# Will this change to a Trainium2 kernel pass its check?

The kernel runs 3 model parts in a row (unet, mamba780, pythia1b) on the 8 cores of one Trainium2 chip. It is written with Tile and Bass and kept as a source tree under src/, which a build step joins into one file. The check builds it, runs it in the instruction-level simulator with the race detector on, and compares the outputs with a reference. The source before the change passes.

## The change

~~~diff
--- a/src/unet/conv.py
+++ b/src/unet/conv.py
@@ -1,21 +1,21 @@
 from src.common import exchange, groupnorm
 from src.unet import share
 from src.unet.config import B2, B3, C1, C2, EPS, G2, G3
-BANKS = (0, 1, 2, 3, 4)
+BANKS = ((5, 6, 7, 0, 1), (2, 3, 4, 5, 6))
 def taps(t):
     return [8 * j + t if t < 8 else 3 * t + j for j in range(3)]
 def bias(kit, out, row, cols, width, **flags):
     ones = kit.m["ones"][0 : row.shape[0], 0:1].to_broadcast([row.shape[0], width])
     return kit.nc.tensor.matmul(out, row[:, cols], ones, **flags)
-def part(kit, w, row, ps, lo, hi, tiles, residual, ready=None):
+def part(kit, w, row, ps, lo, hi, tiles, residual, silu=None):
     nc, m, s = kit.nc, kit.m, kit.s
-    if ready is not None:
-        nc.tensor.wait_ge(s.act, ready)
     if tiles[0] == 0:
+        if silu is not None:
+            nc.tensor.wait_ge(s.act, silu + 1)
         bias(kit, ps, row, slice(0, 128), hi - lo, start=True, stop=False)
     for t in tiles:
-        if ready is not None:
-            nc.tensor.wait_ge(s.act, ready + t)
+        if silu is not None:
+            nc.tensor.wait_ge(s.act, silu + share.chunk(t))
         for j, slot in enumerate(taps(t)):
             stop = t == 9 and j == 2 and not residual
             mm = nc.tensor.matmul(ps, w[:, slot, 0:128], m["hp"][:, t, lo + j : hi + j], start=False, stop=stop)
@@ -24,19 +24,18 @@
             a, z = max(lo, 128 * b), min(hi, 128 * b + 128)
             mm = nc.tensor.matmul(ps[:, a - lo : z - lo], m["xo"][:, b, 0:128], m["identb"][:, a % 128 : a % 128 + z - a], start=False, stop=z == hi)
     return mm
-def rest(kit, n, w, ready):
+def rest(kit, w, ps, silu):
     nc, m, s = kit.nc, kit.m, kit.s
     i = 0
     for t in range(10):
-        nc.tensor.wait_ge(s.act, ready + t)
+        nc.tensor.wait_ge(s.act, silu + share.chunk(t))
         for j, slot in enumerate(taps(t)):
             g = slice(32 * (i % 4), 32 * (i % 4) + 32)
-            mm = nc.tensor.matmul(kit.ps[BANKS[1]][g], w[:, slot, 128:160], m["hp"][:, t, j : j + 512], start=i < 4, stop=i >= 26)
+            mm = nc.tensor.matmul(ps[g], w[:, slot, 128:160], m["hp"][:, t, j : j + 512], start=i < 4, stop=i >= 26)
             i += 1
     mm.then_inc(s.pe)
-def total(kit, row, residual):
+def total(kit, row, out, residual):
     nc, m, s = kit.nc, kit.m, kit.s
-    out = kit.ps[BANKS[3]][0:32]
     nc.tensor.matmul(out, m["sel4"], m["rp"], start=True, stop=False)
     for b in range(4 if residual else 0):
         nc.tensor.matmul(out[:, 128 * b : 128 * b + 128], m["xo"][:, b, 128:160], m["identb"], start=False, stop=False)
@@ -46,54 +45,62 @@
     v, pe, a, g = nc.vector, nc.tensor, nc.scalar, nc.gpsimd
     w, row = m[name], m[name.replace("c", "crow")]
     (_, cut), _ = share.parts(rnd)
-    p0, p1, rem = kit.ps[BANKS[0]][:, 0:cut], kit.ps[BANKS[2]][:, 0 : 512 - cut], kit.ps[BANKS[3]][0:32]
+    banks = [kit.ps[i] for i in BANKS[rnd - 1]]
+    p0, p1, rem = banks[0][:, 0:cut], banks[2][:, 0 : 512 - cut], banks[3][0:32]
     pe.wait_ge(s.par[1], 112)
     for i in range(7):
         pe.wait_ge(s.ring[(load + i) % 8], 16 * ((load + i) // 8 + 1))
-    part(kit, w, row, p0, 0, cut, range(10), residual, n.act - 19).then_inc(s.pe)
-    rest(kit, n, w, n.act - 9)
+    part(kit, w, row, p0, 0, cut, range(10), residual, n.act - 8).then_inc(s.pe)
+    rest(kit, w, banks[1], n.act - 4)
     part(kit, w, row, p1, cut, 512, range(4), residual)
     pe.wait_ge(s.dve, n.dve + 3)
-    total(kit, row, residual)
+    total(kit, row, rem, residual)
     part(kit, w, row, p1, cut, 512, range(4, 10), residual).then_inc(s.pe)
     v.wait_ge(s.sent, n.sent)
     v.wait_ge(s.pe, n.pe + 1)
     v.tensor_copy(m["hs"][:, 0:cut], p0).then_inc(s.dve)
     v.bn_stats(m["bn"][:, 0, 0:6], p0).then_inc(s.dve)
     v.wait_ge(s.pe, n.pe + 2)
-    v.tensor_copy(m["rp"], kit.ps[BANKS[1]]).then_inc(s.dve)
+    v.tensor_copy(m["rp"], banks[1]).then_inc(s.dve)
     v.wait_ge(s.pe, n.pe + 3)
     v.tensor_copy(m["hr"], rem).then_inc(s.dve)
     v.bn_stats(m["bn"][0:32, 1, 0:6], rem).then_inc(s.dve)
     at = groupnorm.moments(kit, n._replace(dve=n.dve + 5), 1, 1).dve
     g.wait_ge(s.credit[0], 16 * rnd)
+    g.wait_ge(s.dve, n.dve + 1)
+    exchange.send(kit, 0, m["G"][:, 0:8, 0:cut], m["hs"][:, 0:cut])
     g.wait_ge(s.dve, n.dve + 4)
-    share.raw(kit, rnd, 0)
+    exchange.send_rem(kit, 0, m["G"][:, :, 0:cut], m["hr"][:, 0:cut])
+    exchange.send_rem(kit, 1, m["G"][:, :, cut:512], m["hr"][:, cut:512])
     a.wait_ge(s.sent, n.sent)
     a.wait_ge(s.pe, n.pe + 4)
     a.copy(m["hs"][:, cut:512], p1).then_inc(s.act)
     g.wait_ge(s.act, n.act + 1)
-    share.raw(kit, rnd, 1)
+    exchange.send(kit, 1, m["G"][:, 0:8, cut:512], m["hs"][:, cut:512])
     v.wait_ge(s.act, n.act + 1)
     v.bn_stats(m["bn"][:, 0, 6:12], m["hs"][:, cut:512]).then_inc(s.dve)
     n = groupnorm.moments(kit, n._replace(pe=n.pe + 4, act=n.act + 1, dve=at + 1, sent=n.sent + 96), 0, 2)
     gain, shift = ((G2, B2), (G3, B3))[rnd - 1]
-    n = groupnorm.affine(kit, n, m["pc"][:, gain], m["pc"][:, shift], m["aff"][:, rnd], kit.ps[BANKS[4]], EPS)
+    n = groupnorm.affine(kit, n, m["pc"][:, gain], m["pc"][:, shift], m["aff"][:, rnd], banks[4], EPS)
     g.wait_ge(s.dve, n.dve)
     share.affine(kit, rnd)
     return n._replace(sent=n.sent + 48)
+def gathered(kit):
+    return lambda t: kit.m["G"][:, t]
 def first(kit, n):
     n = run(kit, n, 1, "c1", C1, False)
-    n = share.activate(kit, n, 1)
-    kit.nc.gpsimd.wait_ge(kit.s.act, n.act)
+    n = share.normalize(kit, n, 1, gathered(kit))
+    n = share.silu(kit, n, 1)
+    kit.nc.gpsimd.wait_ge(kit.s.dve, n.dve)
     exchange.grant(kit, 0, [kit.m["G"]])
     return n
 def second(kit, n):
     nc, m, s = kit.nc, kit.m, kit.s
     n = run(kit, n, 2, "c2", C2, True)
     (_, cut), _ = share.parts(2)
+    banks = [kit.ps[i] for i in BANKS[1]]
     nc.scalar.wait_ge(s.dve, n.dve)
-    for dst, ps in ((m["x2"][:, 0:cut], kit.ps[BANKS[0]][:, 0:cut]), (m["x2"][:, cut:512], kit.ps[BANKS[2]][:, 0 : 512 - cut]), (m["x2r"], kit.ps[BANKS[3]][0:32])):
+    for dst, ps in ((m["x2"][:, 0:cut], banks[0][:, 0:cut]), (m["x2"][:, cut:512], banks[2][:, 0 : 512 - cut]), (m["x2r"], banks[3][0:32])):
         nc.scalar.copy(dst, ps).then_inc(s.act)
-    return share.normalize(kit, n._replace(act=n.act + 3), 2)
+    return share.normalize(kit, n._replace(act=n.act + 3), 2, gathered(kit))
 
--- a/src/unet/intake.py
+++ b/src/unet/intake.py
@@ -5,7 +5,7 @@
 def own(kit, n):
     nc, m, s = kit.nc, kit.m, kit.s
     v = nc.vector
-    main, rem = kit.psb(4)[:, 0:512], kit.psb(5)[0:32, 0:512]
+    main, rem = kit.psb(5)[:, 0:512], kit.psb(6)[0:32, 0:512]
     for ap in (m["mv"], m["hp"][:, :, 0:1], m["hp"][:, :, 513:514]):
         v.memset(ap, 0.0).then_inc(s.dve)
     nc.tensor.wait_ge(s.pool, consts.IDENT)
@@ -29,22 +29,19 @@
         cols = m["xn"].rearrange("p b (r k) -> p b r k", k=160)[:, :, :, 128 + 16 * a : 144 + 16 * a]
         g.tensor_copy(m["xr"][:, a].rearrange("p b (r k) -> p b r k", k=16), cols).then_inc(s.pool)
     return n._replace(pool=n.pool + 2)
-def turn(kit, n, rem):
+def spot(kit, t):
+    return kit.psb(t // 2)[:, 512 * (t % 2) : 512 * (t % 2) + 512]
+def turn(kit, n, tiles, rem):
     nc, m, s = kit.nc, kit.m, kit.s
-    for t in range(10):
-        ps = kit.psb(t % 4)[:, 0:512]
+    for t in tiles:
         nc.tensor.wait_ge(s.ring[X + min(t // 2, 3)], 16)
-        if t >= 4:
-            nc.tensor.wait_ge(s.act, n.act + t - 3)
-        if t >= 8:
+        if t == 8:
             nc.tensor.wait_ge(s.pool, rem)
         for b in range(4):
             x = m["xn"][:, b, 160 * t : 160 * t + 128] if t < 8 else m["xr"][:, t - 8, b]
-            mm = nc.tensor.transpose(ps[:, 128 * b : 128 * b + 128], x, m["identb"])
-        mm.then_inc(s.pe)
-        nc.scalar.wait_ge(s.pe, n.pe + t + 1)
-        nc.scalar.copy(m["G"][:, t], ps).then_inc(s.act)
-    return n._replace(pe=n.pe + 10, act=n.act + 10)
+            mm = nc.tensor.transpose(spot(kit, t)[:, 128 * b : 128 * b + 128], x, m["identb"])
+    mm.then_inc(s.pe)
+    return n._replace(pe=n.pe + 1)
 def parameters(kit, n):
     nc, m, s = kit.nc, kit.m, kit.s
     v, k = nc.vector, len(PARAMS)
@@ -77,14 +74,17 @@
     rem = n.pool
     n = own(kit, n)
     n = parameters(kit, n)
+    n = turn(kit, n, range(6), rem)
     nc.tensor.wait_ge(s.pool, consts.GROUPS)
-    n = groupnorm.affine(kit, n, m["pc"][:, G1], m["pc"][:, B1], m["aff"][:, 0], kit.ps[6], EPS)
+    n = groupnorm.affine(kit, n, m["pc"][:, G1], m["pc"][:, B1], m["aff"][:, 0], kit.ps[7][:, 256:264], EPS)
     g.wait_ge(s.dve, n.dve)
     share.affine(kit, 0)
-    n = turn(kit, n._replace(sent=n.sent + 48), rem)
+    n = turn(kit, n._replace(sent=n.sent + 48), range(6, 10), rem)
     n = head_parameters(kit, n)
-    n = share.activate(kit, n, 0)
-    g.wait_ge(s.act, n.act)
+    nc.vector.wait_ge(s.pe, n.pe)
+    n = share.normalize(kit, n, 0, lambda t: spot(kit, t))
+    n = share.silu(kit, n, 0)
+    g.wait_ge(s.dve, n.dve)
     exchange.grant(kit, 0, [m["G"]])
     return n
 
--- a/src/unet/plan.py
+++ b/src/unet/plan.py
@@ -4,7 +4,7 @@
 ROWS = [
     ("c1", 0, (128, 30, 160), BF16, U_IN, U_C1),
     ("c2", 9600, (128, 30, 160), BF16, U_IN, U_C2),
-    ("G", 19200, (128, 10, 512), BF16, U_IN, U_QKV),
+    ("G", 19200, (128, 10, 512), BF16, U_C1, U_QKV),
     ("wq", 30720, (128, 10, 256), BF16, U_IN, U_QKV),
     ("wk", 35840, (128, 10, 256), BF16, U_IN, U_QKV),
     ("wv", 40960, (128, 10, 256), BF16, U_IN, U_QKV),
--- a/src/unet/share.py
+++ b/src/unet/share.py
@@ -1,34 +1,31 @@
 from src.common import exchange
 from src.common.kit import ACT, ALU
 from src.unet.config import SPLIT
+CHUNKS = (0, 2, 4, 7, 10)
 def parts(rnd):
     return (0, SPLIT[rnd]), (SPLIT[rnd], 512)
+def chunk(t):
+    return 1 + (t >= 2) + (t >= 4) + (t >= 7)
 def affine(kit, rnd):
     aff, dst = kit.m["aff"][:, rnd], kit.m["AF"][:, rnd]
     exchange.send(kit, 2, dst[:, 0:8], aff[:, 0])
     exchange.send_rem(kit, 2, dst, aff[0:32, 1])
-def raw(kit, rnd, i):
-    lo, hi = parts(rnd)[i]
-    exchange.send(kit, i, kit.m["G"][:, 0:8, lo:hi], kit.m["hs"][:, lo:hi])
-    exchange.send_rem(kit, i, kit.m["G"][:, :, lo:hi], kit.m["hr"][:, lo:hi])
-def activate(kit, n, rnd):
-    a, m, s = kit.nc.scalar, kit.m, kit.s
-    af = m["AF"][:, rnd]
-    a.wait_ge(s.act, n.act)
-    a.wait_ge(s.recv[2], 48 * (rnd + 1))
-    for i, (lo, hi) in enumerate(parts(rnd)):
-        if rnd:
-            a.wait_ge(s.recv[i], 48 * rnd)
-        for t in range(10):
-            a.activation(m["hp"][:, t, 1 + lo : 1 + hi], m["G"][:, t, lo:hi], ACT.Silu, bias=af[:, t, 1:2], scale=af[:, t, 0:1]).then_inc(s.act)
-    return n._replace(act=n.act + 20)
-def normalize(kit, n, rnd):
+def normalize(kit, n, rnd, source):
     v, m, s = kit.nc.vector, kit.m, kit.s
     af = m["AF"][:, rnd]
     v.wait_ge(s.recv[2], 48 * (rnd + 1))
     for i, (lo, hi) in enumerate(parts(rnd)):
-        v.wait_ge(s.recv[i], 48 * rnd)
+        if rnd:
+            v.wait_ge(s.recv[i], 48 * rnd)
         for t in range(10):
-            v.tensor_scalar(m["hp"][:, t, 1 + lo : 1 + hi], m["G"][:, t, lo:hi], af[:, t, 0:1], af[:, t, 1:2], ALU.mult, ALU.add).then_inc(s.dve)
+            v.tensor_scalar(m["hp"][:, t, 1 + lo : 1 + hi], source(t)[:, lo:hi], af[:, t, 0:1], af[:, t, 1:2], ALU.mult, ALU.add).then_inc(s.dve)
     return n._replace(dve=n.dve + 20)
+def silu(kit, n, rnd):
+    a, m, s = kit.nc.scalar, kit.m, kit.s
+    for i, (lo, hi) in enumerate(parts(rnd)):
+        for c in range(4):
+            a.wait_ge(s.dve, n.dve - 20 + 10 * i + CHUNKS[c + 1])
+            tiles = m["hp"][:, CHUNKS[c] : CHUNKS[c + 1], 1 + lo : 1 + hi]
+            a.activation(tiles, tiles, ACT.Silu).then_inc(s.act)
+    return n._replace(act=n.act + 8)
 
--- a/src/unet/weights.py
+++ b/src/unet/weights.py
@@ -10,16 +10,19 @@
 def begin(kit):
     nc, m, ins, q = kit.nc, kit.m, kit.ins, kit.nc.scalar
     x = ins["unet_x"].rearrange("(b p) c -> p b c", p=128)
-    stream.issue(kit, X, [(m["xn"][:, :, 320 * i : 320 * i + 320], x[:, :, 320 * i : 320 * i + 320]) for i in range(4)], q)
-    stream.issue(kit, XO, [(m["xo"], x[:, :, bass.ds(kit.core["sync"] * 160, 160)])])
     row = lambda name: ins["unet_" + name] if len(ins["unet_" + name].shape) == 2 else ins["unet_" + name].unsqueeze(0)
+    loads = [(m["xn"][:, :, 320 * i : 320 * i + 320], x[:, :, 320 * i : 320 * i + 320]) for i in range(4)]
+    at = stream.issue(kit, X, loads[:2], q)
     for i, name in enumerate(PARAMS):
         q.dma_start(out=m["urow"][i : i + 1], in_=row(name)).then_inc(kit.s.par[0], 16)
+    stream.issue(kit, at, loads[2:], q)
+    stream.issue(kit, XO, [(m["xo"], x[:, :, bass.ds(kit.core["sync"] * 160, 160)])])
     for name, dst, i in ROWS:
-        q.dma_start(out=m[dst][i : i + 1], in_=row(name)).then_inc(kit.s.par[1], 16)
+        nc.sync.dma_start(out=m[dst][i : i + 1], in_=row(name)).then_inc(kit.s.par[1], 16)
     for i, name in enumerate(HEAD_PARAMS):
         vec = ins["unet_" + name].rearrange("(t k) -> t k", k=128)
-        q.dma_start(out=m["hrow"][10 * i : 10 * i + 10], in_=vec).then_inc(kit.s.par[1], 16)
+        nc.sync.dma_start(out=m["hrow"][10 * i : 10 * i + 10], in_=vec).then_inc(kit.s.par[1], 16)
+    stream.hold(kit, kit.s.ring[X + 2], 16)
 def conv(kit, name, at):
     src = kit.ins["unet_w_" + name].rearrange("j k c -> (j k) c")
     return stream.issue(kit, at, by_tiles(kit.m[name], src, 3))
~~~

## Review

The diff moves PSUM banks, the G tile's lifetime, the silu split between vector and scalar, and the DMA queues. Which files does src/ hold, so that the definitions the change touches can be located?

~~~text
$ wc -l src/*
    1 src/NAME
  206 src/build.py
   23 src/common/arena.py
   44 src/common/consts.py
   16 src/common/exchange.py
   34 src/common/groupnorm.py
   35 src/common/kit.py
    3 src/common/params.py
   13 src/common/stream.py
   10 src/main.py
   12 src/mamba/config.py
   17 src/mamba/handover.py
   22 src/mamba/out.py
   54 src/mamba/plan.py
   38 src/mamba/prenorm.py
   49 src/mamba/proj.py
   66 src/mamba/ssd.py
   40 src/mamba/weights.py
   62 src/pythia/attn.py
    9 src/pythia/cache.py
   19 src/pythia/config.py
   29 src/pythia/ffn.py
   22 src/pythia/final.py
   34 src/pythia/norm.py
   40 src/pythia/plan.py
   32 src/pythia/weights.py
   52 src/schedule.py
  167 src/unet/attn.py
   16 src/unet/config.py
   98 src/unet/conv.py
   89 src/unet/intake.py
   47 src/unet/output.py
   43 src/unet/plan.py
   33 src/unet/share.py
   41 src/unet/weights.py
 1516 total
~~~

The listing showed the files of src/, with src/unet/intake.py at 89 lines and src/unet/conv.py at 98. In what order does src/unet/intake.py issue its work, and which semaphores does each step raise and wait for?

~~~text
$ cat -n src/unet/intake.py | sed -n '1,80p'
1	from concourse import bass
2	from src.common import consts, exchange, groupnorm, params
3	from src.unet import share
4	from src.unet.config import B1, EPS, G1, HEAD_PARAMS, PARAMS, X, XO
5	def own(kit, n):
6	    nc, m, s = kit.nc, kit.m, kit.s
7	    v = nc.vector
8	    main, rem = kit.psb(4)[:, 0:512], kit.psb(5)[0:32, 0:512]
9	    for ap in (m["mv"], m["hp"][:, :, 0:1], m["hp"][:, :, 513:514]):
10	        v.memset(ap, 0.0).then_inc(s.dve)
11	    nc.tensor.wait_ge(s.pool, consts.IDENT)
12	    nc.tensor.wait_ge(s.ring[XO], 16)
13	    for lo, hi, ps in ((128, 160, rem), (0, 128, main)):
14	        for b in range(4):
15	            mm = nc.tensor.transpose(ps[:, 128 * b : 128 * b + 128], m["xo"][:, b, lo:hi], m["identb"])
16	        mm.then_inc(s.pe)
17	    v.wait_ge(s.dve, n.dve + 1)
18	    v.wait_ge(s.pe, n.pe + 1)
19	    v.bn_stats(m["bn"][0:32, 1, 0:6], rem).then_inc(s.dve)
20	    v.wait_ge(s.pe, n.pe + 2)
21	    v.bn_stats(m["bn"][:, 0, 0:6], main).then_inc(s.dve)
22	    n = groupnorm.moments(kit, n._replace(pe=n.pe + 2, dve=n.dve + 5), 1, 1)
23	    return groupnorm.moments(kit, n, 0, 1)
24	def pick_rem(kit, n):
25	    g, m, s = kit.nc.gpsimd, kit.m, kit.s
26	    for i in range(4):
27	        g.wait_ge(s.ring[X + i], 16)
28	    for a in range(2):
29	        cols = m["xn"].rearrange("p b (r k) -> p b r k", k=160)[:, :, :, 128 + 16 * a : 144 + 16 * a]
30	        g.tensor_copy(m["xr"][:, a].rearrange("p b (r k) -> p b r k", k=16), cols).then_inc(s.pool)
31	    return n._replace(pool=n.pool + 2)
32	def turn(kit, n, rem):
33	    nc, m, s = kit.nc, kit.m, kit.s
34	    for t in range(10):
35	        ps = kit.psb(t % 4)[:, 0:512]
36	        nc.tensor.wait_ge(s.ring[X + min(t // 2, 3)], 16)
37	        if t >= 4:
38	            nc.tensor.wait_ge(s.act, n.act + t - 3)
39	        if t >= 8:
40	            nc.tensor.wait_ge(s.pool, rem)
41	        for b in range(4):
42	            x = m["xn"][:, b, 160 * t : 160 * t + 128] if t < 8 else m["xr"][:, t - 8, b]
43	            mm = nc.tensor.transpose(ps[:, 128 * b : 128 * b + 128], x, m["identb"])
44	        mm.then_inc(s.pe)
45	        nc.scalar.wait_ge(s.pe, n.pe + t + 1)
46	        nc.scalar.copy(m["G"][:, t], ps).then_inc(s.act)
47	    return n._replace(pe=n.pe + 10, act=n.act + 10)
48	def parameters(kit, n):
49	    nc, m, s = kit.nc, kit.m, kit.s
50	    v, k = nc.vector, len(PARAMS)
51	    nc.tensor.wait_ge(s.par[0], 16 * k)
52	    params.turn(kit, m["urow"][:, 0:128], kit.psb(7)[:, 0:k])
53	    params.turn(kit, m["urow"][:, 128:160], kit.psb(7)[0:32, k : 2 * k]).then_inc(s.pe)
54	    v.memset(m["pc"], 0.0).then_inc(s.dve)
55	    v.wait_ge(s.dve, n.dve + 1)
56	    v.wait_ge(s.pe, n.pe + 1)
57	    v.tensor_copy(m["pc"][:, :, 0], kit.psb(7)[:, 0:k]).then_inc(s.dve)
58	    v.tensor_copy(m["pc"][0:32, :, 1], kit.psb(7)[0:32, k : 2 * k]).then_inc(s.dve)
59	    return n._replace(pe=n.pe + 1, dve=n.dve + 3)
60	def head_parameters(kit, n):
61	    nc, m, s = kit.nc, kit.m, kit.s
62	    g, core, k = nc.gpsimd, kit.core["gpsimd"], 10 * len(HEAD_PARAMS)
63	    nc.tensor.wait_ge(s.par[1], 112)
64	    nc.tensor.wait_ge(s.dve, n.dve)
65	    params.turn(kit, m["hrow"], kit.psb(7)[:, 0:k]).then_inc(s.pe)
66	    nc.vector.wait_ge(s.pe, n.pe + 1)
67	    nc.vector.tensor_copy(m["ph"], kit.psb(7)[:, 0:k]).then_inc(s.dve)
68	    g.wait_ge(s.dve, n.dve + 1)
69	    mine = m["ph"].rearrange("p (k t) -> p k t", t=10)
70	    g.tensor_copy(m["po"][:, :, 0:1], mine[:, :, bass.ds(core, 1)]).then_inc(s.pool)
71	    g.tensor_copy(m["po"][:, :, 1:2], mine[:, :, bass.ds(core // 4 + 8, 1)]).then_inc(s.pool)
72	    return n._replace(pe=n.pe + 1, dve=n.dve + 1, pool=n.pool + 2)
73	def run(kit, n):
74	    nc, m, s = kit.nc, kit.m, kit.s
75	    g = nc.gpsimd
76	    n = pick_rem(kit, n)
77	    rem = n.pool
78	    n = own(kit, n)
79	    n = parameters(kit, n)
80	    nc.tensor.wait_ge(s.pool, consts.GROUPS)
~~~

The listing showed src/unet/plan.py at 43 lines, the file where the diff moves the start of G from U_IN to U_C1. Which tiles lie at which offsets, and from which phase until which?

~~~text
$ cat -n src/unet/plan.py | sed -n '1,43p'
1	from src.common.arena import BF16, F32, U_AT, U_C1, U_C2, U_IN, U_O, U_QKV
2	D = 168064
3	E = D + 24576
4	ROWS = [
5	    ("c1", 0, (128, 30, 160), BF16, U_IN, U_C1),
6	    ("c2", 9600, (128, 30, 160), BF16, U_IN, U_C2),
7	    ("G", 19200, (128, 10, 512), BF16, U_IN, U_QKV),
8	    ("wq", 30720, (128, 10, 256), BF16, U_IN, U_QKV),
9	    ("wk", 35840, (128, 10, 256), BF16, U_IN, U_QKV),
10	    ("wv", 40960, (128, 10, 256), BF16, U_IN, U_QKV),
11	    ("wo", 46080, (128, 10, 160), BF16, U_IN, U_O),
12	    ("xo", 49280, (128, 4, 160), BF16, U_IN, U_C2),
13	    ("hp", D, (128, 10, 514), BF16, U_IN, U_QKV),
14	    ("xn", D + 10304, (128, 4, 1280), BF16, U_IN, U_IN),
15	    ("Gm", D + 10304, (128, 8, 640), BF16, U_QKV, U_O),
16	    ("hs", D + 20544, (128, 640), BF16, U_IN, U_O),
17	    ("hr", D + 21824, (32, 512), BF16, U_IN, U_O),
18	    ("hx", D + 22848, (128, 10, 128), BF16, U_QKV, U_QKV),
19	    ("xr", E + 864, (128, 2, 4, 128), BF16, U_IN, U_IN),
20	    ("x2", E + 864, (128, 512), F32, U_C2, U_O),
21	    ("x2r", E + 2912, (32, 512), F32, U_C2, U_O),
22	    ("rp", E + 4960, (128, 512), F32, U_C1, U_O),
23	    ("urow", E + 7008, (6, 160), BF16, U_IN, U_IN),
24	    ("crow1", E + 7328, (2, 160), BF16, U_IN, U_C1),
25	    ("crow2", E + 7648, (1, 160), BF16, U_IN, U_C2),
26	    ("urow_o", E + 7968, (1, 160), BF16, U_IN, U_O),
27	    ("hrow", E + 8288, (30, 128), BF16, U_IN, U_IN),
28	    ("pc", E + 8544, (128, 6, 2), F32, U_IN, U_C2),
29	    ("ph", E + 8608, (128, 30), F32, U_IN, U_IN),
30	    ("po", E + 8736, (128, 3, 2), F32, U_IN, U_AT),
31	    ("bn", E + 8768, (128, 2, 12), F32, U_IN, U_C2),
32	    ("mv", E + 8864, (128, 2, 3), F32, U_IN, U_C2),
33	    ("gs", E + 8896, (4, 4), F32, U_IN, U_C2),
34	    ("aff", E + 8928, (128, 3, 2, 2), F32, U_IN, U_C2),
35	    ("AF", E + 8992, (128, 3, 10, 2), F32, U_IN, U_QKV),
36	    ("q", 0, (128, 640), BF16, U_QKV, U_AT),
37	    ("km", 1280, (128, 2, 512), BF16, U_QKV, U_AT),
38	    ("va", 3328, (128, 4, 256), BF16, U_QKV, U_AT),
39	    ("p", 5376, (128, 4, 512), BF16, U_AT, U_AT),
40	    ("pT", 9472, (128, 4, 512), BF16, U_AT, U_AT),
41	    ("mixn", 13568, (128, 5, 128), BF16, U_AT, U_O),
42	    ("smax", 14848, (128, 40), F32, U_AT, U_AT),
43	]
~~~

The listing showed src/unet/weights.py at 41 lines, where the diff reorders the x loads and moves rows to the sync queue. Which ring slots, queues and counts do these loads use?

~~~text
$ cat -n src/unet/weights.py | sed -n '1,41p'
1	from concourse import bass
2	from src.common import stream
3	from src.unet.config import C1, C2, HEAD_PARAMS, PARAMS, ROWS, WK, X, XO
4	def by_tiles(dst, src, taps=1):
5	    yield dst[:, 0 : 8 * taps], src.rearrange("(t x) c -> x t c", x=160)[0:128]
6	    rows = src.rearrange("(j r x) c -> j r x c", j=taps, x=160)
7	    for a in range(2):
8	        for j in range(taps):
9	            yield dst[:, (8 + a) * taps + j], rows[j][:, 128 + 16 * a : 144 + 16 * a]
10	def begin(kit):
11	    nc, m, ins, q = kit.nc, kit.m, kit.ins, kit.nc.scalar
12	    x = ins["unet_x"].rearrange("(b p) c -> p b c", p=128)
13	    stream.issue(kit, X, [(m["xn"][:, :, 320 * i : 320 * i + 320], x[:, :, 320 * i : 320 * i + 320]) for i in range(4)], q)
14	    stream.issue(kit, XO, [(m["xo"], x[:, :, bass.ds(kit.core["sync"] * 160, 160)])])
15	    row = lambda name: ins["unet_" + name] if len(ins["unet_" + name].shape) == 2 else ins["unet_" + name].unsqueeze(0)
16	    for i, name in enumerate(PARAMS):
17	        q.dma_start(out=m["urow"][i : i + 1], in_=row(name)).then_inc(kit.s.par[0], 16)
18	    for name, dst, i in ROWS:
19	        q.dma_start(out=m[dst][i : i + 1], in_=row(name)).then_inc(kit.s.par[1], 16)
20	    for i, name in enumerate(HEAD_PARAMS):
21	        vec = ins["unet_" + name].rearrange("(t k) -> t k", k=128)
22	        q.dma_start(out=m["hrow"][10 * i : 10 * i + 10], in_=vec).then_inc(kit.s.par[1], 16)
23	def conv(kit, name, at):
24	    src = kit.ins["unet_w_" + name].rearrange("j k c -> (j k) c")
25	    return stream.issue(kit, at, by_tiles(kit.m[name], src, 3))
26	def heads(kit, name, at):
27	    core, dst, src = kit.core["sync"], kit.m["w" + name], kit.ins["unet_w_" + name]
28	    loads = []
29	    for lo, col in ((0, core * 128), (128, core // 4 * 128 + 1024)):
30	        loads += by_tiles(dst[:, :, lo : lo + 128], src[:, bass.ds(col, 128)])
31	    return stream.issue(kit, at, loads)
32	def run(kit):
33	    begin(kit)
34	    conv(kit, "c1", C1)
35	    conv(kit, "c2", C2)
36	    stream.hold(kit, kit.s.recv[2], 96)
37	    at = WK
38	    for name in "kqv":
39	        at = heads(kit, name, at)
40	    src = kit.ins["unet_w_o"].rearrange("(t p) c -> p t c", p=128)
41	    return stream.issue(kit, at, [(kit.m["wo"], src)])
~~~

The listing showed src/common/stream.py at 13 lines; the diff calls stream.issue with a returned value and stream.hold. What do issue and hold return, wait for and raise?

~~~text
$ cat -n src/common/stream.py | sed -n '1,13p'
1	from src.common.kit import RING
2	def hold(kit, sem, value):
3	    kit.nc.sync.wait_ge(sem, value)
4	def issue(kit, first, loads, engine=None):
5	    q, ring = engine or kit.nc.sync, kit.s.ring
6	    loads = list(loads)
7	    for i, (dst, src) in enumerate(loads, first):
8	        if i >= RING:
9	            q.wait_ge(ring[i % RING], 16 * (i // RING))
10	        q.dma_start(out=dst, in_=src).then_inc(ring[i % RING], 16)
11	    return first + len(loads)
12	def rows(tensor):
13	    return tensor.rearrange("(t p) c -> p t c", p=128)
~~~

The listing showed src/common/groupnorm.py at 34 lines; the diff hands affine a new PSUM slice. Which banks do moments and affine write, and what do they wait for?

~~~text
$ cat -n src/common/groupnorm.py | sed -n '1,34p'
1	from src.common.kit import ALU
2	def moments(kit, n, i, rows):
3	    v, s = kit.nc.vector, kit.s
4	    part = slice(0, 32) if i else slice(0, 128)
5	    mv, bn = kit.m["mv"][part, i], kit.m["bn"][part, i]
6	    v.wait_ge(s.dve, n.dve)
7	    v.bn_aggr(mv[:, 0:2], bn[:, 0 : 6 * rows]).then_inc(s.dve)
8	    v.wait_ge(s.dve, n.dve + 1)
9	    v.scalar_tensor_tensor(mv[:, 2:3], mv[:, 0:1], mv[:, 0:1], mv[:, 1:2], ALU.mult, ALU.add).then_inc(s.dve)
10	    return n._replace(dve=n.dve + 2)
11	def affine(kit, n, gain, shift, aff, ps, eps):
12	    nc, m, s = kit.nc, kit.m, kit.s
13	    v, pe, gs = nc.vector, nc.tensor, m["gs"]
14	    sums, back = ps[0:4, 0:2], ps[:, 4:8]
15	    pe.wait_ge(s.dve, n.dve)
16	    pe.matmul(sums, m["indr"], m["mv"][0:32, 1, 0::2], start=True, stop=False)
17	    pe.matmul(sums, m["indm"], m["mv"][:, 0, 0::2], start=False, stop=True).then_inc(s.pe)
18	    v.wait_ge(s.pe, n.pe + 1)
19	    v.tensor_copy(gs[:, 0:2], sums).then_inc(s.dve)
20	    v.wait_ge(s.dve, n.dve + 1)
21	    v.scalar_tensor_tensor(gs[:, 2:3], gs[:, 0:1], gs[:, 0:1], gs[:, 1:2], ALU.mult, ALU.subtract, reverse1=True).then_inc(s.dve)
22	    v.wait_ge(s.dve, n.dve + 2)
23	    v.tensor_scalar(gs[:, 3:4], gs[:, 2:3], 0.0, eps, ALU.max, ALU.add).then_inc(s.dve)
24	    nc.gpsimd.wait_ge(s.dve, n.dve + 3)
25	    nc.gpsimd.tensor_tensor(gs[:, 1:2], gs[:, 3:4], m["mhalf"][0:4], ALU.pow).then_inc(s.pool)
26	    pe.wait_ge(s.pool, n.pool + 1)
27	    pe.matmul(back[:, 0:2], m["back"][:, 0], gs[:, 0:2], start=True, stop=True)
28	    pe.matmul(back[:, 2:4], m["back"][:, 1], gs[:, 0:2], start=True, stop=True).then_inc(s.pe)
29	    v.wait_ge(s.pe, n.pe + 2)
30	    v.tensor_tensor(aff[:, :, 0], back[:, 1::2], gain, ALU.mult).then_inc(s.dve)
31	    v.wait_ge(s.dve, n.dve + 4)
32	    for i in range(2):
33	        v.scalar_tensor_tensor(aff[:, i, 1:2], back[:, 2 * i : 2 * i + 1], aff[:, i, 0:1], shift[:, i : i + 1], ALU.mult, ALU.subtract, reverse1=True).then_inc(s.dve)
34	    return n._replace(pe=n.pe + 2, dve=n.dve + 6, pool=n.pool + 1)
~~~

Hazards named: BANKS[1] leaves live results in banks 2, 4 and 5 that src/unet/attn.py may overwrite; part may read the column beyond the first silu half; bank 7 is shared; the order of the sends and the queues of some loads change; G starts later. Which banks does attn write first, after which waits?

~~~text
$ cat -n src/unet/attn.py | sed -n '1,80p'
1	from concourse import bass
2	from src.common import exchange
3	from src.common.kit import ACT, ALU, AX, N
4	from src.unet.config import BK, BQ, BV, WK, WQ, WV
5	PE_AT, ACT_AT, DVE_AT = (8, 12, 17, 22, 26), (8, 12, 17, 22, 25), (6, 11, 16, 21, 24)
6	PE_END, ACT_END, DVE_END = 31, 29, 27
7	S_AT = (4, 7, 11, 15, 20)
8	O_AT = (12, 17, 22, 26, 30)
9	M_AT = (15 + 1, 20 + 1, 25, 29, 31)
10	MOUT_AT = (17, 22, 25, 28, 29)
11	P_AT = (3, 4, 7, 8, 11, 12, 15, 16, 20, 21)
12	MAX_AT = (2, 3, 4, 5, 7, 8, 12, 13, 17, 18)
13	def scores(kit, n, b):
14	    nc, m, s = kit.nc, kit.m, kit.s
15	    for h in range(2):
16	        rows = slice(64 * h, 64 * h + 64)
17	        mm = nc.tensor.matmul(kit.ps[(2 + h, 6 + h)[b % 2]], m["q"][rows, 128 * b : 128 * b + 128], m["km"][rows, b // 4], start=True, stop=True)
18	    mm.then_inc(s.pe)
19	def project_pe(kit, n):
20	    nc, m, s = kit.nc, kit.m, kit.s
21	    pe = nc.tensor
22	    def weights(first):
23	        for load in range(first, first + 3):
24	            pe.wait_ge(s.ring[load % 8], 16 * (load // 8 + 1))
25	    def tiles(bank, w, lo, rhs, width):
26	        for t in range(10):
27	            if bank == 0:
28	                pe.wait_ge(s.dve, n.dve - 9 + t)
29	            mm = pe.matmul(kit.ps[bank][:, 0:width], m[w][:, t, lo : lo + 128], rhs(t), start=t == 0, stop=t == 9)
30	        mm.then_inc(s.pe)
31	    def values(b):
32	        for t in range(10):
33	            ps = kit.ps[6 + b // 2][:, 256 * (b % 2) : 256 * (b % 2) + 256]
34	            mm = pe.matmul(ps, m["hp"][:, t, 1 + 128 * b : 129 + 128 * b], m["wv"][:, t], start=t == 0, stop=t == 9)
35	        return mm
36	    h = lambda t: m["hp"][:, t, 1:513]
37	    weights(WK)
38	    pe.wait_ge(s.act, n.act)
39	    tiles(0, "wk", 0, h, 512)
40	    weights(WQ)
41	    tiles(1, "wq", 0, h, 512)
42	    weights(WV)
43	    weights(WV + 3)
44	    values(0)
45	    values(1).then_inc(s.pe)
46	    pe.wait_ge(s.act, n.act + 1)
47	    pe.wait_ge(s.dve, n.dve + 1)
48	    scores(kit, n, 0)
49	    values(2)
50	    values(3).then_inc(s.pe)
51	    weights(WK + 3)
52	    tiles(4, "wk", 128, h, 512)
53	    pe.wait_ge(s.act, n.act + 5)
54	    scores(kit, n, 1)
55	    weights(WQ + 3)
56	    pe.wait_ge(s.pool, n.pool + 2)
57	    tiles(5, "wq", 128, lambda t: m["hx"][:, t], 128)
58	def attend_pe(kit, n):
59	    nc, m, s = kit.nc, kit.m, kit.s
60	    pe = nc.tensor
61	    def turn_mix(b):
62	        pe.wait_ge(s.dve, n.dve + DVE_AT[b] + (5 if b < 3 else 3))
63	        pe.transpose(kit.psb(4 + b % 2)[:, 512:640], m["mixn"][:, b], m["identb"]).then_inc(s.pe)
64	    for b in range(5):
65	        for h in range(2):
66	            pe.wait_ge(s.act, n.act + (ACT_AT[b - 1] + 1 + h if b else P_AT[h]))
67	            for r in range(4):
68	                part = slice(128 * r, 128 * r + 128)
69	                mm = pe.transpose(kit.psb(h)[:, part], m["p"][:, (2 * b + h) % 4, part], m["identb"])
70	            mm.then_inc(s.pe)
71	        if b < 3:
72	            pe.wait_ge(s.act, n.act + P_AT[2 * b + 1])
73	            if b == 2:
74	                pe.wait_ge(s.dve, n.dve + 6)
75	            scores(kit, n, b + 2)
76	        if b:
77	            turn_mix(b - 1)
78	        if b == 1:
79	            pe.wait_ge(s.dve, n.dve + 6)
80	        for h in range(2):
~~~

In attn.py, tiles(0) is the first user of a bank, behind weights(WK) and s.act >= n.act at lines 37 to 39; n.act counts the three x2 copies in the diff, so banks 2, 4 and 5 are drained first. What are SPLIT, the ring indices X, XO, C1, C2, WK and the name lists in src/unet/config.py?

~~~text
$ cat -n src/unet/config.py | sed -n '1,16p'
1	EPS = 1e-06
2	SPEC = ("core_a", "core_b", "hbm")
3	PARAMS = ("g_r1", "b_r1", "g_r2", "b_r2", "g_at", "b_at")
4	G1, B1, G2, B2, G3, B3 = range(6)
5	ROWS = (("b_c1c", "crow1", 0), ("time", "crow1", 1), ("b_c2c", "crow2", 0), ("b_o", "urow_o", 0))
6	SHARDS = {
7	    "unet_w_c1": (None, None, SPEC),
8	    "unet_w_c2": (None, None, SPEC),
9	    "unet_w_o": (None, SPEC),
10	    "unet_time": (None, SPEC),
11	    **{"unet_" + n: (SPEC,) for n in PARAMS + ("b_c1c", "b_c2c", "b_o")},
12	}
13	HEAD_PARAMS = ("b_q", "b_k", "b_v")
14	BQ, BK, BV = range(3)
15	SPLIT = (256, 254, 252)
16	X, XO, C1, C2, WK, WQ, WV, WO, END = 0, 4, 5, 12, 19, 25, 31, 37, 38
~~~

SPLIT is (256, 254, 252) and X, XO, C1 are 0, 4, 5, so loads[2:] land on ring slots 2 and 3 as before. Conv 1 with cut 254 reads hp up to column 255, written by a first half reaching column 256. Which operations and banks does src/common/consts.py use before the intake, and which tiles lie there?

~~~text
$ cat -n src/common/consts.py | sed -n '1,44p'
1	from src.common.arena import BF16, F32, P_END, U_C2, U_IN
2	from src.common.kit import ALU, AX
3	OFF = 203616
4	ROWS = [
5	    ("identf", OFF, (128, 128), F32, U_IN, P_END),
6	    ("identb", OFF + 512, (128, 128), BF16, U_IN, P_END),
7	    ("tri", OFF + 768, (128, 128), F32, U_IN, P_END),
8	    ("fence", OFF + 1280, (128, 128), BF16, U_IN, P_END),
9	    ("ones", OFF + 1536, (128, 128), BF16, U_IN, P_END),
10	    ("onesf", OFF + 1792, (128, 32), F32, U_IN, P_END),
11	    ("sel4", OFF + 1920, (128, 32), F32, U_IN, P_END),
12	    ("mhalf", OFF + 2048, (128, 1), F32, U_IN, P_END),
13	    ("indm", OFF + 2080, (128, 4), F32, U_IN, U_C2),
14	    ("indr", OFF + 2112, (32, 4), F32, U_IN, U_C2),
15	    ("back", OFF + 2144, (4, 2, 128), F32, U_IN, U_C2),
16	]
17	FILLS = (("identf", 1.0), ("mhalf", -0.5), ("indm", 1.0 / 40.0), ("indr", 1.0 / 40.0), ("back", 1.0), ("tri", 1.0), ("fence", 0.0), ("ones", 1.0), ("onesf", 1.0))
18	IDENT, GROUPS = 2, 9
19	def build(kit, n):
20	    nc, m, s = kit.nc, kit.m, kit.s
21	    v, g = nc.vector, nc.gpsimd
22	    def keep(ap, pattern, base, per_partition, op=ALU.is_ge, fill=0.0):
23	        g.affine_select(ap, ap, pattern, op, fill, base=base, channel_multiplier=per_partition).then_inc(s.pool)
24	    for name, value in FILLS:
25	        v.memset(m[name], value).then_inc(s.dve)
26	    g.wait_ge(s.dve, n.dve + 1)
27	    keep(m["identf"], [[-1, 128]], 0, 1, ALU.is_equal)
28	    g.wait_ge(s.pool, n.pool + 1)
29	    g.tensor_copy(m["identb"], m["identf"]).then_inc(s.pool)
30	    g.wait_ge(s.dve, n.dve + 5)
31	    keep(m["indm"], [[-40, 4]], 0, 1)
32	    keep(m["indr"], [[1, 4]], -3, 0)
33	    keep(m["back"][:, 0], [[1, 128]], 0, -40)
34	    keep(m["back"][:, 1], [[0, 128]], -3, 1)
35	    g.wait_ge(s.pool, n.pool + 6)
36	    keep(m["indm"], [[40, 4]], 39, -1)
37	    keep(m["back"][:, 0], [[-1, 128]], 39, 40)
38	    keep(m["back"][:, 1], [[-1, 128]], 31, 0)
39	    g.wait_ge(s.dve, n.dve + 7)
40	    keep(m["tri"], [[1, 128]], 0, -1)
41	    keep(m["fence"], [[1, 128]], 0, -1, fill=-1e30)
42	    v.wait_ge(s.pool, n.pool + 1)
43	    v.tensor_reduce(m["sel4"], m["identf"].rearrange("p (g k) -> p k g", g=4), AX.X, ALU.add).then_inc(s.dve)
44	    return n._replace(dve=n.dve + 10, pool=n.pool + 11)
~~~

consts.py lines 19 to 44 use vector and gpsimd and no PSUM bank. Where else in src/ are the changed helpers, the credits, the par semaphores and the release grants used?

~~~text
$ grep -rnE 'share\.|BANKS|activate|\braw\(|s\.par|credit|grant\(|recv\[|s\.gone|conv\.|intake\.|stream\.hold' src
src/schedule.py:19:        n = intake.run(kit, n)
src/schedule.py:20:        n = conv.first(kit, n)
src/schedule.py:21:        n = conv.second(kit, n)
src/schedule.py:25:            g.wait_ge(s.recv[lane], 48)
src/schedule.py:27:        g.wait_ge(s.gone, 64)
src/common/kit.py:22:        self.credit = [tc.alloc_semaphore(f"credit{i}", fresh=True) for i in range(3)]
src/common/exchange.py:2:def grant(kit, which, bufs):
src/common/exchange.py:3:    kit.nc.gpsimd.remote_sem_update_broadcast(kit.s.credit[which], kit.s.gone, release=bufs)
src/common/exchange.py:5:    kit.nc.gpsimd.remote_dma_broadcast_einops(dst, src, remote_sem=kit.s.recv[lane], local_sem=kit.s.sent, repeat=PATTERN)
src/common/exchange.py:15:            dst[:, 8 + a], src[16 * a : 16 * a + 16], remote_sem=kit.s.recv[lane], local_sem=kit.s.sent, repeat="R p c -> S (R p) c"
src/unet/intake.py:51:    nc.tensor.wait_ge(s.par[0], 16 * k)
src/unet/intake.py:63:    nc.tensor.wait_ge(s.par[1], 112)
src/unet/intake.py:83:    share.affine(kit, 0)
src/unet/intake.py:86:    n = share.activate(kit, n, 0)
src/unet/intake.py:88:    exchange.grant(kit, 0, [m["G"]])
src/unet/output.py:9:    pe.wait_ge(s.recv[2], 160)
src/unet/output.py:10:    pe.wait_ge(s.recv[3], 16)
src/unet/output.py:18:    conv.bias(kit, mine, m["urow_o"], slice(0, 128), 512, start=True, stop=False)
src/unet/output.py:23:    conv.bias(kit, other, m["urow_o"], slice(128, 160), 512, start=False, stop=False)
src/unet/output.py:24:    pe.wait_ge(s.recv[4], 16)
src/unet/output.py:41:    g.wait_ge(s.credit[2], 16)
src/unet/attn.py:152:    exchange.grant(kit, 1, [m["Gm"]])
src/unet/attn.py:156:    exchange.grant(kit, 2, [m["G0"]])
src/unet/attn.py:157:    g.wait_ge(s.credit[1], 16)
src/unet/conv.py:4:BANKS = (0, 1, 2, 3, 4)
src/unet/conv.py:34:            mm = nc.tensor.matmul(kit.ps[BANKS[1]][g], w[:, slot, 128:160], m["hp"][:, t, j : j + 512], start=i < 4, stop=i >= 26)
src/unet/conv.py:39:    out = kit.ps[BANKS[3]][0:32]
src/unet/conv.py:48:    (_, cut), _ = share.parts(rnd)
src/unet/conv.py:49:    p0, p1, rem = kit.ps[BANKS[0]][:, 0:cut], kit.ps[BANKS[2]][:, 0 : 512 - cut], kit.ps[BANKS[3]][0:32]
src/unet/conv.py:50:    pe.wait_ge(s.par[1], 112)
src/unet/conv.py:64:    v.tensor_copy(m["rp"], kit.ps[BANKS[1]]).then_inc(s.dve)
src/unet/conv.py:69:    g.wait_ge(s.credit[0], 16 * rnd)
src/unet/conv.py:71:    share.raw(kit, rnd, 0)
src/unet/conv.py:76:    share.raw(kit, rnd, 1)
src/unet/conv.py:81:    n = groupnorm.affine(kit, n, m["pc"][:, gain], m["pc"][:, shift], m["aff"][:, rnd], kit.ps[BANKS[4]], EPS)
src/unet/conv.py:83:    share.affine(kit, rnd)
src/unet/conv.py:87:    n = share.activate(kit, n, 1)
src/unet/conv.py:89:    exchange.grant(kit, 0, [kit.m["G"]])
src/unet/conv.py:94:    (_, cut), _ = share.parts(2)
src/unet/conv.py:96:    for dst, ps in ((m["x2"][:, 0:cut], kit.ps[BANKS[0]][:, 0:cut]), (m["x2"][:, cut:512], kit.ps[BANKS[2]][:, 0 : 512 - cut]), (m["x2r"], kit.ps[BANKS[3]][0:32])):
(51 lines in all)
~~~

No other file in src/ uses share.activate, share.raw or BANKS; grants remain four, which fits gone 64 at schedule.py line 27, and credit[0] is waited at conv.py line 69. The new silu calls activation without bias or scale, in place. How do other calls in src/ use activation, and which pass a bias?

~~~text
$ grep -rnE 'activation\(|ACT\.' src
src/mamba/proj.py:14:        nc.scalar.activation(m["uS"][:, k], cv, ACT.Silu)
src/mamba/proj.py:21:        nc.scalar.activation(m["sz"][:, b], ps, ACT.Silu, scale=m["rst"][:, b : b + 1])
src/mamba/proj.py:32:    nc.scalar.activation(m["dl"], m["dx"], ACT.Abs)
src/mamba/proj.py:33:    nc.scalar.activation(m["dl"], m["dl"], ACT.Exp, scale=-1.0)
src/mamba/proj.py:34:    nc.scalar.activation(m["dl"], m["dl"], ACT.Ln, bias=1.0)
src/mamba/proj.py:36:    nc.scalar.activation(m["aneg"], m["alog"], ACT.Exp)
src/mamba/proj.py:46:    nc.scalar.activation(flat("ec"), total, ACT.Exp)
src/mamba/proj.py:47:    nc.scalar.activation(flat("elr"), flat("lr"), ACT.Exp)
src/mamba/proj.py:48:    nc.scalar.activation(flat("dte"), flat("dte"), ACT.Exp)
src/mamba/ssd.py:39:        nc.scalar.activation(fd[:, h], ps, ACT.Exp, bias=m["nlr"][:, b, h : h + 1])
src/mamba/ssd.py:55:    nc.scalar.activation(m["t1"], m["y"], ACT.Square, accum_out=ys[:, 384:386].bitcast(F32))
src/pythia/attn.py:48:    nc.scalar.activation(m["pr"][:, 0:129], m["sall"][:, 0:129], ACT.Exp, bias=sx[:, 1:2], scale=0.0625, accum_out=sx[:, 2:3])
src/pythia/ffn.py:17:    nc.scalar.activation(m["hid"], pre, ACT.Gelu_apprx_tanh)
src/unet/attn.py:93:        a.activation(m["km"][:, i], kit.ps[4 * i], ACT.Identity, bias=m["po"][:, BK, i : i + 1]).then_inc(s.act)
src/unet/attn.py:102:            a.activation(m["p"][:, u % 4], kit.ps[(2 + h, 6 + h)[b % 2]], ACT.Exp, bias=sm[:, u : u + 1], accum_out=sm[:, 10 + u : 11 + u]).then_inc(s.act)
src/unet/attn.py:105:        a.activation(m["hs"][:, 128 * b : 128 * b + 128], kit.psb(4 + b % 2)[:, 512:640], ACT.Identity, bias=m["po"][:, BV, b // 4 : b // 4 + 1]).then_inc(s.act)
src/unet/share.py:23:            a.activation(m["hp"][:, t, 1 + lo : 1 + hi], m["G"][:, t, lo:hi], ACT.Silu, bias=af[:, t, 1:2], scale=af[:, t, 0:1]).then_inc(s.act)
~~~

Calls without bias or scale stand at proj.py lines 14, 32 and 36 and ffn.py line 17, with float arguments too; in-place use stands at proj.py line 33. Silu's default bias and the effect of its extra bfloat16 rounding on tolerance stay unread and are weighed as open. Does the changed kernel pass build, race detection and comparison?

## Verdict

1. The change leaves transposed x in PSUM banks 0 to 4, splits affine (vector) from silu (scalar, in place), rotates conv banks and moves loads.
2. Banks: conv 1 starts in 5, 6 and 7, whose intake reads precede normalize on vector; total enters bank 0 behind s.dve n.dve+3, after normalize. Conv 2 takes banks 2 to 6 behind silu(1). attn.py line 38 waits for n.act, including the x2 copies.
3. Bank 7: affine waits s.dve (groupnorm.py line 15) after the parameter reads; head_parameters waits at intake.py line 64.
4. hp: previously twenty scalar increments, now eight; n.act-8, n.act-4 and chunk match CHUNKS. SPLIT (256, 254, 252): conv 1 reads to column 255 of 256 written, conv 2 to 253 of 254.
5. G: grants follow normalize's s.dve count, and conv.py line 69 waits credit[0]. Each lane still gets one send and one send_rem.
6. Loads: stream.py lines 7 to 10 keep ring slots 2 and 3; par[1] still gets four plus three loads, 112. The hold awaits a scalar-queue load, with no wait seen ahead of it in weights.py or consts.py, so no cycle.
7. Greatest risk: bank reuse, closed in 2 and 3. Open: silu's default bias, unread but also used at proj.py line 14, and extra bfloat16 rounding, likely within tolerance.

Forecast: passes.

## The check

~~~text
tile_stack_unet_mamba780_pythia1b.py: 33 modules, 1351 lines
Relative error of output 0 in the simulator: 3.717e-03
Relative error of output 1 in the simulator: 5.305e-03
Relative error of output 2 in the simulator: 5.973e-03
1 passed
~~~

## What the pass rests on

The run passed with relative errors of 3.717e-03, 5.305e-03 and 5.973e-03, which answers the rounding question. The bank order of BANKS is taken as the chief support, since normalize reads banks 0 to 4 straight from PSUM. Does putting the first convolution's p0 into bank 0 and rem into bank 5 make the check fail, and by what message?

The first tuple of BANKS puts p0 in bank 5, which the intake's vector work has left before normalize begins. In bank 0 the opening bias matmul waits, besides the par[1] and ring loads, for silu + 1 on s.act, the first chunk of the first half, which itself waits for two normalize increments. Vector still has the second halves of tiles 0 and 1 to read from bank 0, and nothing orders those reads before the tensor engine's write. The race detector should report bank 0.

~~~diff
--- a/src/unet/conv.py
+++ b/src/unet/conv.py
@@ -1,7 +1,7 @@
 from src.common import exchange, groupnorm
 from src.unet import share
 from src.unet.config import B2, B3, C1, C2, EPS, G2, G3
-BANKS = ((5, 6, 7, 0, 1), (2, 3, 4, 5, 6))
+BANKS = ((0, 6, 7, 5, 1), (2, 3, 4, 5, 6))
 def taps(t):
     return [8 * j + t if t < 8 else 3 * t + j for j in range(3)]
 def bias(kit, out, row, cols, width, **flags):
~~~

A data race in the simulator: the race detector likely reports RaceCondition or PsumBankConflict on bank0 between a tensor engine matmul of conv 1 and a vector tensor_scalar of normalize.

~~~text
tile_stack_unet_mamba780_pythia1b.py: 33 modules, 1351 lines
E   concourse.bass_interp.WorkerRaceCondition: Worker process crashed during simulation: 1 (exit code 1), 2 (exit code 1), 3 (exit code 1), 4 (exit code 1), 5 (exit code 1), 7 (exit code 1), 8 (exit code 1)
E   Worker 1 raised bass_rust.PsumBankConflict: PSUM bank conflict (core 0): DVE READ(bank0) and the earlier PE WRITE(bank0) both use PSUM bank 0, partitions 0-31, and nothing orders them: the earlier instruction is PE instruction #66 and engine DVE is only synchronized with PE instructions through #55. Two engines may not access one 2048-byte PSUM bank within the same 32-partition quadrant at the same time, reads included and whether or not their bytes overlap (here partitions 0-127 on PE and 0-127 on DVE): the bank is one single-ported RAM per partition and the hardware does not arbitrate. On trn2 the NEFF runs to completion and NRT reports TRAINIUM_NC_ERROR_TYPE_PSUM_COLLISION (NRT_EXEC_COMPLETED_WITH_ERR, code 1004), a colliding read can return corrupted data and a colliding Activation or DVE write is mostly dropped; measured for every pairing of a PE write, an Activation read or write and a DVE read or write in one block, clean across quadrants and across banks. Order the two with a semaphore wait, or put them on different banks. (neuron-cc's scheduler fences such pairs, in a pa
E   Prior Instruction I-532 :  PE Matmult wait:S[act_at]>=2 out=[dt.float32@bank0_set:[[512, 128], [1, 254]]] in=[dt.bfloat16@timed_kernel/hp_113_set+1542:[[5140, 128], [1, 254]], dt.bfloat16@timed_kernel/c1_105_set+480:[[4800, 128], [1, 128]]] start_tensor_calc=False stop_tensor_calc=False tile_size=(128, 128) tile_position=(0, 0)  layer=timed_kernel
E   Current Instruction I-481 : DVE TensorScalarPtr out=[dt.bfloat16@timed_kernel/hp_113_set+257:[[5140, 128], [1, 256]]] in=[dt.bfloat16@bank0_set+256:[[1024, 128], [1, 256]], dt.float32@timed_kernel/AF_135_set:[[60, 128], [1, 1]], dt.float32@timed_kernel/AF_135_set+1:[[60, 128], [1, 1]]] op0=AluOpType.mult reverse0=False op1=AluOpType.add reverse1=False apply_transpose=False is_tensor_scalar_addr=False is_scalar_tensor_tensor=False is_tensor_tensor_scan=False negate_second_output=False  update:S[dve_at]++1 layer=timed_kernel
E   Prior WRITE AP: PhysicalAccessPattern(ap=[[512, 128], [1, 254]], offset=0, dtype=dt.float32, dynamic_ap_info=None, memref='bank0', memsetref='bank0_set', shape_register=None, bass_ap=None)
E   Current READ AP: PhysicalAccessPattern(ap=[[1024, 128], [1, 256]], offset=256, dtype=dt.bfloat16, dynamic_ap_info=None, memref='bank0', memsetref='bank0_set', shape_register=None, bass_ap=None)
E   Prior Instruction Traceback:
E     File "test_sim_stack_unet_mamba780_pythia1b.py", line 1161, in test_tile_stack_unet_mamba780_pythia1b
E       _rtest()
E     File "test_sim_stack_unet_mamba780_pythia1b.py", line 867, in test_tile_stack_unet_mamba780_pythia1b
E       _ret = tile_stack_unet_mamba780_pythia1b_kernel(tc, ins, outs)
E     File "src/main.py:10, in tile_stack_unet_mamba780_pythia1b_kernel
E       schedule__run(kit)
E     File "src/schedule.py:30, in schedule__run
E       n = schedule__unet(kit)
E     File "src/schedule.py:20, in schedule__unet
E       n = unet_conv__first(kit, n)
E     File "src/unet/conv.py:91, in unet_conv__first
E       n = unet_conv__run(kit, n, 1, "c1", unet_config__C1, False)
E     File "src/unet/conv.py:53, in unet_conv__run
E       unet_conv__part(kit, w, row, p0, 0, cut, range(10), residual, n.act - 8).then_inc(s.pe)
E     File "src/unet/conv.py:21, in unet_conv__part
E       mm = nc.tensor.matmul(ps, w[:, slot, 0:128], m["hp"][:, t, lo + j : hi + j], start=False, stop=stop)
E   Current Instruction Traceback:
E     File "test_sim_stack_unet_mamba780_pythia1b.py", line 1161, in test_tile_stack_unet_mamba780_pythia1b
E       _rtest()
E     File "test_sim_stack_unet_mamba780_pythia1b.py", line 867, in test_tile_stack_unet_mamba780_pythia1b
E       _ret = tile_stack_unet_mamba780_pythia1b_kernel(tc, ins, outs)
E     File "src/main.py:10, in tile_stack_unet_mamba780_pythia1b_kernel
E       schedule__run(kit)
E     File "src/schedule.py:30, in schedule__run
E       n = schedule__unet(kit)
E     File "src/schedule.py:19, in schedule__unet
E       n = unet_intake__run(kit, n)
E     File "src/unet/intake.py:85, in unet_intake__run
E       n = unet_share__normalize(kit, n, 0, lambda t: unet_intake__spot(kit, t))
E     File "src/unet/share.py:21, in unet_share__normalize
E       v.tensor_scalar(m["hp"][:, t, 1 + lo : 1 + hi], source(t)[:, lo:hi], af[:, t, 0:1], af[:, t, 1:2], common_kit__ALU.mult, common_kit__ALU.add).then_inc(s.dve)
E   (The other workers' errors are in this exception's `raised`, and on stderr.)
1 failed
~~~

## Why

In src/unet/share.py, the intake's normalize reads the transposed x in PSUM banks 0 to 4 in two halves, while conv 1 may begin after the first silu chunk on s.act. The changed BANKS in src/unet/conv.py puts p0 in bank 5, outside those banks; total reaches bank 0 behind s.dve at n.dve + 3, after normalize. The try exchanged banks 0 and 5: a conv 1 matmul waiting for act_at >= 2 and a vector read of a second half met unordered in bank 0, and worker 1 raised PsumBankConflict. That bears out p0's bank; the runs do not isolate total's wait, the silu counts, the grants or the moved loads. In these runs a unet matmul into a reused bank held where awaited counts covered the bank's earlier reads, and failed where one was left unordered.

Read before the verdict: src/unet/intake.py:1-80, src/unet/plan.py:1-43, src/unet/weights.py:1-41, src/common/stream.py:1-13, src/common/groupnorm.py:1-34, src/unet/attn.py:1-80, src/unet/config.py:1-16, src/common/consts.py:1-44.
